# Will this change to a Trainium2 kernel pass its check?

The kernel runs 3 model parts in a row (bertl, mixerl, mpt1b) on the 8 cores of one Trainium2 chip. It is written with Tile and Bass and kept as a source tree under src/, which a build step joins into one file. The check builds it, runs it in the instruction-level simulator with the race detector on, and compares the outputs with a reference. The source before the change passes.

## The change

~~~diff
--- a/src/bertl/attention.py
+++ b/src/bertl/attention.py
@@ -38,9 +38,10 @@
         weave([lambda t=t: first.tile(t) for t in range(TT)], fillers + self._values(0, 1))
         first.negate()
         second.tile(0)
-        emit(*self._values(2), lambda: first.place(0, 6), *self._values(3), lambda: first.place(1, 7), *self._values(4))
+        emit(*self._values(2), lambda: first.place(0, 0), lambda: first.place(1, 1), *self._values(3, 4))
         weave(self._weights(0, Banks(arena, [6])), [lambda t=t: second.tile(t) for t in range(1, TT)])
         k.stream.free(3)
+        k.exchange.open()
         second.negate()
         two = Banks(arena, [4, 6])
         units = self._weights(1, two)
--- a/src/bertl/ffn.py
+++ b/src/bertl/ffn.py
@@ -24,8 +24,9 @@
         self.w_down = [self.k.stream.take(f"wdown{j}") for j in range(4)]
     def down_other(self, name, banks=None):
         self.sets[name].down_other(self.w_down, banks or self.banks)
-    def down_own(self, name, sum_banks, banks=None):
+    def down_own(self, name, sum_banks, banks=None, act_only=False):
         part = self.sets[name]
+        part.act_only = act_only
         return part.down_own(self.w_down, banks or self.banks, "bdown", sum_banks, part.hT)
     def add_back(self, name, total):
         self.sets[name].add_back(total)
--- a/src/bertl/layer.py
+++ b/src/bertl/layer.py
@@ -9,25 +9,26 @@
 def start(k):
     attention = Attention(k)
     attention.transposes()
-    k.consts.make_columns(Banks(k.arena, [0, 1]))
+    k.consts.make_table(0, 0)
     k.consts.scale_columns("bq", PAIRS, SCALE)
     attention.projections()
     mpt1b_norm.prepare(k)
-    mixerl_tokens.prepare(k)
     attention.run()
-    k.stream.hold()
     parts = proj.begin(k)
-    k.rows.spread(Banks(k.arena, (0, 1, 2, 3)))
-    k.warm.run(4, 0)
+    k.consts.make_table(1, 3)
+    k.rows.spread(("gm0", "bm0", "gt", "bt"), Banks(k.arena, (0, 1, 2, 3)))
+    k.warm.run(8, 0)
     hT, rest = proj.run(k, attention, parts)
     ffn = Ffn(k)
     ffn.share("kept", hT)
     ffn.up("kept", 0)
     ffn.share("rest", rest.to_features())
     ffn.up("kept", 1)
-    k.stream.issue(2)
+    mixerl_tokens.load(k)
+    k.stream.issue(6)
     ffn.take_down()
     ffn.down_other("kept")
+    mixerl_tokens.prepare(k)
     total = ffn.down_own("kept", (0, 1))
     ffn.add_back("kept", total)
     return *rows(k, "kept", total), ffn
--- a/src/bertl/load_x.py
+++ b/src/bertl/load_x.py
@@ -7,14 +7,15 @@
     x, block, xs = k.ins["bertl_x"], pid // 4, []
     for t in range(TT):
         tile = k.arena.sb(f"xs{t}", [P, D], BF16)
-        load(k, k.tc.alloc_semaphore(f"xs{t}"), tile, [(tile[:], x[bass.ds(block * BLOCK + t * P, P), :])])
+        load(k, k.tc.alloc_semaphore(f"xs{t}"), [tile], [(tile[:], x[bass.ds(block * BLOCK + t * P, P), :])])
         xs.append(tile)
     k.put(xs=xs)
-def load_own(k, pid):
-    x = k.ins["bertl_x"]
-    for name, rows, pieces in (("x_kept", KEPT, KEPT_PIECES), ("x_rest", REST, REST_PIECES)):
+def load_own(k, pid, tile, pieces):
+    x, tiles, pieces = k.ins["bertl_x"], [tile], list(pieces)
+    for name, rows, places in (("x_kept", KEPT, KEPT_PIECES), ("x_rest", REST, REST_PIECES)):
         tile = k.arena.sb(name, [rows, D], BF16)
-        parts = [(tile[first : first + n, :], rows_of_one(x, n, base, pid)) for first, n, base in pieces]
-        load(k, k.tc.alloc_semaphore(name), tile, parts)
+        pieces += [(tile[first : first + n, :], rows_of_one(x, n, base, pid)) for first, n, base in places]
+        tiles.append(tile)
         k.put(**{name: tile})
+    load(k, k.tc.alloc_semaphore("own"), tiles, pieces)
 
--- a/src/bertl/out.py
+++ b/src/bertl/out.py
@@ -3,16 +3,16 @@
 from src.common.norm import RowStats, gain_bias_rows
 from src.common.outputs import RowsOut
 from src.common.tokens import KEPT, KEPT_PIECES, REST, REST_PIECES
-def rows(k, name, total):
+def rows(k, name, total, act=True):
     count, pieces = {"kept": (KEPT, KEPT_PIECES), "rest": (REST, REST_PIECES)}[name]
     stats = RowStats(k, count, 2)
     for h in range(2):
         stats.add(total.half(h))
-    stats.finish(EPS, shift=True)
+    stats.finish(EPS, shift=act)
     y = k.arena.sb(f"y_{name}", [P, D], BF16)
     halves = [slice(h * CHUNK, (h + 1) * CHUNK) for h in range(2)]
     stats.normalize(y[:count, halves[0]], total.half(0))
-    stats.normalize_act(y[:count, halves[1]], total.half(1))
+    (stats.normalize_act if act else stats.normalize)(y[:count, halves[1]], total.half(1))
     gain, bias = k.rows["gm0"], k.rows["bm0"]
     for cols in halves:
         gain_bias_rows(k, y[:count, cols], y[:count, cols], gain[:count, cols], bias[:count, cols])
--- a/src/bertl/plan.py
+++ b/src/bertl/plan.py
@@ -17,8 +17,7 @@
     Buf("mixR", KT * REST * 2, "b.proj", "b.proj"),
     Buf("x_kept", D * 2, "b.load", "b.proj"),
     Buf("x_rest", D * 2, "b.load", "b.proj"),
-    Buf("bo", D * 2, "b.load", "b.proj"),
-    Buf("n_kept", D * 2, "b.proj", "b.proj"),
+        Buf("n_kept", D * 2, "b.proj", "b.proj"),
     Buf("n_rest", D * 2, "b.proj", "b.up"),
     *(Buf(f"hT_{n}", KT * t * 2, "b.proj", last) for n, t, last in SETS),
     *(Buf(f"other_{n}", KT * t * 2, "b.attn", last) for n, t, last in SETS),
@@ -26,7 +25,7 @@
     *(Buf(f"back_{n}", KT * t * 2, "b.proj", last) for n, t, last in SETS),
     *(Buf(f"{f}_{n}", KT * t * 2, "b.down", last) for n, t, last in SETS for f in ("forth", "zT")),
     *(Buf(n, D * 2, "b.proj", "m.up") for n in ("gm0", "bm0")),
-    Buf("packed_rows", 4 * D * 2, "b.load", "b.proj"),
+    Buf("packed_rows", 5 * D * 2, "b.load", "b.proj"),
     Buf("y_kept", D * 2, "b.out", "m.up"),
     Buf("y_rest", D * 2, "m.join", "m.up"),
 ]
--- a/src/bertl/proj.py
+++ b/src/bertl/proj.py
@@ -14,7 +14,7 @@
     def begin(self):
         k, rows, x = self.k, self.rows, self.k.take(f"x_{self.name}")
         for ps, cols in zip(self.ps, HALVES):
-            k.nc.tensor.matmul(ps[:rows], lhsT=k.consts.ones[0:1, :rows], rhs=k.consts.singles["bo"][0:1, cols], start=True, stop=False)
+            k.nc.tensor.matmul(ps[:rows], lhsT=k.consts.ones[0:1, :rows], rhs=k.rows.single("bo", cols), start=True, stop=False)
             k.nc.tensor.matmul(ps[:rows], lhsT=k.consts.ident[:rows, :rows], rhs=x[:rows, cols], start=False, stop=False)
     def project(self, mix, w):
         for ps, cols in zip(self.ps, HALVES):
--- a/src/common/arrival.py
+++ b/src/common/arrival.py
@@ -1,3 +1,23 @@
+class Sends:
+    def __init__(self, k):
+        self.k, self.sem, self.count = k, k.tc.alloc_semaphore("sent"), 0
+    def arrival(self):
+        self.count += 1
+        return self.k.tc.alloc_semaphore(f"arrived{self.count}", fresh=True)
+    def section(self, increments, tiles, releases=()):
+        return Send(self.k, self.sem, increments, tiles, releases)
+class Send:
+    def __init__(self, k, sem, increments, tiles, releases):
+        self.k, self.releases = k, releases
+        self.critical = k.tc.tile_critical(done={(sem, increments): [*tiles, *releases]})
+    def __enter__(self):
+        self.critical.__enter__()
+        pool = self.k.nc.gpsimd
+        if self.releases:
+            pool.clobber_nop([pool.lower_ap(t[:]) for t in self.releases])
+        return pool
+    def __exit__(self, *exc):
+        return self.critical.__exit__(*exc)
 class Arrival:
     def __init__(self, sem, count, tile):
         self.sem, self.count, self.tile = sem, count, tile
--- a/src/common/consts.py
+++ b/src/common/consts.py
@@ -1,24 +1,24 @@
 from concourse import masks
 from src.common.dims import ALU, BF16, F32, P
 from src.common.stream import load
-COLUMN_GROUPS = (
-    ("bq", "bertl_b_q", 2),
-    ("bk", "bertl_b_k", 2),
-    ("bv", "bertl_b_v", 2),
-    ("ga", "bertl_g_a", 8),
-    ("ba", "bertl_b_a", 8),
-    ("bup", "bertl_b_up", 16),
-    ("bdown", "bertl_b_down", 8),
-    ("btu", "mixerl_b_tu0", 4),
-    ("gc", "mixerl_g_c0", 8),
-    ("bc", "mixerl_b_c0", 8),
-    ("cup", "mixerl_b_c0up", 16),
-    ("cdown", "mixerl_b_c0down", 8),
-    ("gm", "mpt1b_g_m", 16),
+TABLES = (
+    (("bq", "bertl_b_q", 2), ("bk", "bertl_b_k", 2), ("bv", "bertl_b_v", 2)),
+    (
+        ("ga", "bertl_g_a", 8),
+        ("ba", "bertl_b_a", 8),
+        ("bup", "bertl_b_up", 16),
+        ("bdown", "bertl_b_down", 8),
+        ("btu", "mixerl_b_tu0", 4),
+        ("gc", "mixerl_g_c0", 8),
+        ("bc", "mixerl_b_c0", 8),
+        ("cup", "mixerl_b_c0up", 16),
+        ("cdown", "mixerl_b_c0down", 8),
+        ("gm", "mpt1b_g_m", 16),
+    ),
 )
 class Consts:
     def __init__(self, k):
-        self.k, self.where, self.tables, self.singles = k, {}, [], {}
+        self.k, self.where, self.tables, self.raw = k, {}, {}, {}
         nc, arena = k.nc, k.arena
         self.ident = arena.sb("ident", [P, P], BF16)
         masks.make_identity(nc, self.ident[:])
@@ -26,31 +26,20 @@
         nc.vector.memset(self.ones[:], 1.0)
         self.minus_half = arena.sb("minus_half", [P, 1], F32)
         nc.gpsimd.memset(self.minus_half[:], -0.5)
-    def load_columns(self):
-        tables, at = [], 0
-        for name, source, n in COLUMN_GROUPS:
-            if not tables or at + n > P:
-                tables.append([])
-                at = 0
-            tables[-1].append((name, source, n, at))
+    def load_table(self, t, engine):
+        rows, pieces, at = self.k.arena.sb("col_rows", [P, P], BF16, part=t * P * 2), [], 0
+        for name, source, n in TABLES[t]:
+            pieces.append((rows[at : at + n, :], self.k.ins[source][:].rearrange("(k p) -> k p", p=P)))
+            self.where[name] = (t, at)
             at += n
-        self.raw = []
-        for t, groups in enumerate(tables):
-            rows = self.k.arena.sb("col_rows", [P, P], BF16, part=t * P * 2)
-            pieces = []
-            for name, source, n, at in groups:
-                pieces.append((rows[at : at + n, :], self.k.ins[source][:].rearrange("(k p) -> k p", p=P)))
-                self.where[name] = (t, at)
-            load(self.k, self.k.tc.alloc_semaphore(f"columns{t}"), rows, pieces, self.k.nc.scalar)
-            self.raw.append((rows, groups[-1][3] + groups[-1][2]))
-    def make_columns(self, banks):
-        nc = self.k.nc
-        for t, (rows, used) in enumerate(self.raw):
-            ps = banks.tile([P, P], BF16, "col")
-            nc.tensor.transpose(ps[:, :used], rows[:used, :], self.ident[:used, :used])
-            table = self.k.arena.sb(f"col_table{t}", [P, P], F32)
-            nc.vector.tensor_copy(table[:, :used], ps[:, :used])
-            self.tables.append(table)
+        load(self.k, self.k.tc.alloc_semaphore(f"columns{t}"), [rows], pieces, engine)
+        self.raw[t] = (rows, at)
+    def make_table(self, t, bank):
+        rows, used = self.raw[t]
+        ps = self.k.arena.ps(bank, [P, P], BF16, "col")
+        self.k.nc.tensor.transpose(ps[:, :used], rows[:used, :], self.ident[:used, :used])
+        self.tables[t] = self.k.arena.sb(f"col_table{t}", [P, P], F32)
+        self.k.nc.vector.tensor_copy(self.tables[t][:, :used], ps[:, :used])
     def scale_columns(self, name, count, factor):
         t, at = self.where[name]
         view = self.tables[t][:, at : at + count]
@@ -58,8 +47,4 @@
     def column(self, name, k=0):
         t, at = self.where[name]
         return self.tables[t][:, at + k : at + k + 1]
-    def load_single(self, name, source):
-        tile = self.k.arena.sb(name, [1, self.k.ins[source].shape[0]], BF16)
-        load(self.k, self.k.tc.alloc_semaphore(f"row_{name}"), tile, [(tile[:], self.k.ins[source][:].unsqueeze(0))])
-        self.singles[name] = tile
 
--- a/src/common/exchange.py
+++ b/src/common/exchange.py
@@ -3,16 +3,12 @@
 ARRIVALS = 2 * CORES
 class Exchange:
     def __init__(self, k):
-        self.k, self.count = k, 0
+        self.k = k
     def _broadcast(self, out, src, releases, **word):
-        tc, pool = self.k.tc, self.k.nc.gpsimd
-        arrived = tc.alloc_semaphore(f"arrived{self.count}", fresh=True)
-        sent = tc.alloc_semaphore(f"sent{self.count}", fresh=True)
-        self.count += 1
-        with tc.tile_critical(done={(sent, pool.remote_dma_broadcast_local_sem_inc): [src[0], out[0], *releases]}):
-            if releases:
-                pool.clobber_nop([pool.lower_ap(t[:]) for t in releases])
-            pool.remote_dma_broadcast_einops(out[1], src[1], remote_sem=arrived, local_sem=sent, **word)
+        sends = self.k.sends
+        arrived = sends.arrival()
+        with sends.section(self.k.nc.gpsimd.remote_dma_broadcast_local_sem_inc, [src[0], out[0]], releases) as pool:
+            pool.remote_dma_broadcast_einops(out[1], src[1], remote_sem=arrived, local_sem=sends.sem, **word)
         return Arrival(arrived, ARRIVALS, out[0])
     def open(self):
         arena = self.k.arena
--- a/src/common/outputs.py
+++ b/src/common/outputs.py
@@ -5,7 +5,7 @@
     def __init__(self, k, name, count, width, out, pieces):
         self.out, self.pieces = out, pieces
         self.every = k.nc.dram_tensor(f"{name}_every", [CORES, count, width], BF16)
-        self.root = ToRoot(k, name, self.every)
+        self.root = ToRoot(k, self.every)
     def send(self, tile, rows):
         self.root.send(self.every, tile, rows)
     def store(self):
--- a/src/common/pair.py
+++ b/src/common/pair.py
@@ -3,17 +3,13 @@
 ENGINES = 16
 class Pair:
     def __init__(self, k):
-        self.k, self.count = k, 0
+        self.k = k
     def swap(self, out, src, releases=()):
-        tc, pool = self.k.tc, self.k.nc.gpsimd
-        arrived = tc.alloc_semaphore(f"pair_arrived{self.count}", fresh=True)
-        sent = tc.alloc_semaphore(f"pair_sent{self.count}", fresh=True)
-        self.count += 1
-        with tc.tile_critical(done={(sent, ENGINES): [src, out, *releases]}):
-            if releases:
-                pool.clobber_nop([pool.lower_ap(t[:]) for t in releases])
+        sends = self.k.sends
+        arrived = sends.arrival()
+        with sends.section(ENGINES, [src, out], releases) as pool:
             for arm in pool.switch_core_id(n=ARMS):
                 pid, routing_id, mask = route(arm, rank_of(arm) ^ 1, ENGINES)
-                pool.remote_dma(out[:], src[:], arrived, sent, pid, routing_id, mask)
+                pool.remote_dma(out[:], src[:], arrived, sends.sem, pid, routing_id, mask)
         return Arrival(arrived, ENGINES, out)
 
--- a/src/common/root.py
+++ b/src/common/root.py
@@ -4,16 +4,15 @@
 from src.common.dims import CORES
 ENGINES = 8
 class ToRoot:
-    def __init__(self, k, name, buffer):
+    def __init__(self, k, buffer):
         self.k, self.buffer = k, buffer
-        self.arrived = k.tc.alloc_semaphore(f"{name}_arrived", fresh=True)
-        self.sent = k.tc.alloc_semaphore(f"{name}_sent", fresh=True)
+        self.arrived = k.sends.arrival()
     def send(self, slots, tile, source):
-        pool = self.k.nc.gpsimd
-        with self.k.tc.tile_critical(done={(self.sent, ENGINES): [tile, self.buffer[:]]}):
+        sends = self.k.sends
+        with sends.section(ENGINES, [tile, self.buffer[:]]) as pool:
             for arm in pool.switch_core_id(n=ARMS):
                 pid, routing_id, mask = route(arm, 0, ENGINES)
-                pool.remote_dma(slots[rank_of(arm)], source, self.arrived, self.sent, pid, routing_id, mask)
+                pool.remote_dma(slots[rank_of(arm)], source, self.arrived, sends.sem, pid, routing_id, mask)
     def stores(self, stores):
         sync = self.k.nc.sync
         for arm in self.k.tc.SwitchCoreId([mybir.EngineType.SP], n=ARMS):
--- a/src/common/rows.py
+++ b/src/common/rows.py
@@ -1,16 +1,16 @@
 from src.common.dims import BF16, CHUNK, F32, P
-from src.common.stream import load
 class Rows:
     def __init__(self, k, sources):
         self.k, self.sources, self.tiles = k, sources, {}
-    def load(self):
-        k = self.k
-        self.packed = k.arena.sb("packed_rows", [1, len(self.sources), 1024], BF16)
-        pieces = [(self.packed[:, i, :], k.ins[s][:].unsqueeze(0)) for i, s in enumerate(self.sources.values())]
-        load(k, k.tc.alloc_semaphore("packed_rows"), self.packed, pieces)
-    def spread(self, banks):
+    def pieces(self):
+        self.packed = self.k.arena.sb("packed_rows", [1, len(self.sources), 1024], BF16)
+        return self.packed, [(self.packed[:, i, :], self.k.ins[s][:].unsqueeze(0)) for i, s in enumerate(self.sources.values())]
+    def single(self, name, cols):
+        return self.packed[:, list(self.sources).index(name), cols]
+    def spread(self, names, banks):
         nc = self.k.nc
-        for i, name in enumerate(self.sources):
+        for name in names:
+            i = list(self.sources).index(name)
             tile = self.tiles[name] = self.k.arena.sb(name, [P, 1024], BF16)
             for h in range(2):
                 cols, ps = slice(h * CHUNK, (h + 1) * CHUNK), banks.tile([P, CHUNK], F32, "row")
--- a/src/common/state.py
+++ b/src/common/state.py
@@ -8,6 +8,7 @@
     scratch: object = None
     consts: object = None
     stream: object = None
+    sends: object = None
     exchange: object = None
     pair: object = None
     rows: object = None
--- a/src/common/stream.py
+++ b/src/common/stream.py
@@ -9,9 +9,9 @@
     name: str
     shape: tuple
     pieces: tuple
-def load(k, sem, tile, pieces, engine=None, after=None):
+def load(k, sem, tiles, pieces, engine=None, after=None):
     engine = engine or k.nc.sync
-    with k.tc.tile_critical(done={(sem, DMA_INC * len(pieces)): [tile]}) as section:
+    with k.tc.tile_critical(done={(sem, DMA_INC * len(pieces)): tiles}) as section:
         for out, source in pieces:
             engine.dma_start(out=out, in_=source).then_inc(sem, DMA_INC)
     if after is not None:
@@ -29,7 +29,7 @@
         while count and self.free_slots and self.issued < len(self.loads):
             one, slot = self.loads[self.issued], self.free_slots.popleft()
             tile = self.k.arena.sb(f"ring{slot}", one.shape, BF16)
-            load(self.k, self.sems[slot], tile, [(tile[where], source) for where, source in one.pieces], after=self.gate)
+            load(self.k, self.sems[slot], [tile], [(tile[where], source) for where, source in one.pieces], after=self.gate)
             self.tiles[self.issued], self.gate = tile, None
             self.used.append(slot)
             self.issued += 1
--- a/src/mixerl/channels.py
+++ b/src/mixerl/channels.py
@@ -37,6 +37,7 @@
     shared.down_other(w, banks)
     total = shared.down_own(w, banks, "cdown", (0, 1))
     shared.add_back(total)
+    k.warm.run(9, 2)
     k.stream.free(4)
     y1 = k.arena.sb("y1", [KEPT, D], BF16)
     stats = RowStats(k, KEPT, 2)
--- a/src/mixerl/plan.py
+++ b/src/mixerl/plan.py
@@ -5,9 +5,9 @@
 from src.common.tokens import KEPT, KEPT_PIECES, rows_of_all
 BUFS = [
     *(Buf(n, D * 2, "b.proj", "m.norm") for n in ("gt", "bt")),
-    Buf("btd", 2, "b.load", "m.join"),
-    Buf("wtd", 4 * 768 * 2, "b.load", "b.attn"),
-    Buf("wtd_own", 4 * 768 * 2, "b.load", "m.tokens"),
+    Buf("btd", 2, "b.up", "m.join"),
+    Buf("wtd", 4 * 768 * 2, "b.up", "b.down"),
+    Buf("wtd_own", 4 * 768 * 2, "b.down", "m.tokens"),
     Buf("h0", D * 2, "m.norm", "m.tokens"),
     Buf("h0A", D * 2, "b.attn", "m.tokens"),
     Buf("gT", 4 * P * 2, "m.tokens", "m.tokens"),
--- a/src/mixerl/tokens.py
+++ b/src/mixerl/tokens.py
@@ -15,13 +15,13 @@
     tile = k.arena.sb("h2_other", [P, D // P, KEPT], BF16)
     k.put(h2_other=tile)
     return tile
-def load(k, pid):
-    raw = k.arena.sb("wtd", [P, HT, 768], BF16)
-    stream_load(k, k.tc.alloc_semaphore("wtd"), raw, [(raw[:], k.ins["mixerl_w_td0"].rearrange("(k p) n -> p k n", p=P))])
+def load(k):
+    raw, pid = k.arena.sb("wtd", [P, HT, 768], BF16), k.nc.sync.partition_id()
     bias = k.arena.sb("btd", [KEPT, 1], BF16)
     column = k.ins["mixerl_b_td0"][:].unsqueeze(1)
     pieces = [(bias[first : first + n, :], rows_of_one(column, n, base, pid)) for first, n, base in KEPT_PIECES]
-    stream_load(k, k.tc.alloc_semaphore("btd"), bias, pieces)
+    pieces.append((raw[:], k.ins["mixerl_w_td0"].rearrange("(k p) n -> p k n", p=P)))
+    stream_load(k, k.tc.alloc_semaphore("wtd"), [raw, bias], pieces)
     k.put(wtd_raw=raw, btd=bias)
 def prepare(k):
     nc, arena = k.nc, k.arena
--- a/src/mpt1b/layer.py
+++ b/src/mpt1b/layer.py
@@ -12,7 +12,7 @@
     banks = Banks(k.arena, (4, 5, 6, 7, 2, 3))
     hid = mlp.up(k, folded.w, arrival.tile, banks)
     pick = k.take("pick")
-    images = [ToRoot(k, f"y2_{c}", k.nc.dram_tensor(f"y2_image{c}", [TOKENS, CHUNK], BF16)) for c in range(CHUNKS)]
+    images = [ToRoot(k, k.nc.dram_tensor(f"y2_image{c}", [TOKENS, CHUNK], BF16)) for c in range(CHUNKS)]
     w = [k.stream.take(f"tdown{j}") for j in range(4)]
     waiting = []
     for c in range(CHUNKS):
--- a/src/schedule.py
+++ b/src/schedule.py
@@ -3,6 +3,7 @@
 from src.bertl import plan as bertl_plan
 from src.bertl.out import rows as bertl_rows
 from src.common.arena import Banks, Buf, open_arena
+from src.common.arrival import Sends
 from src.common.consts import Consts
 from src.common.dims import CHUNK_BYTES
 from src.common.exchange import Exchange
@@ -22,12 +23,12 @@
 from src.mpt1b import plan as mpt1b_plan
 SLOTS, LATE_SLOTS = 14, 4
 LATE_FROM = "b.out"
-ROWS = {"gm0": "bertl_g_m", "bm0": "bertl_b_m", "gt": "mixerl_g_t0", "bt": "mixerl_b_t0"}
+ROWS = {"bo": "bertl_b_o", "gm0": "bertl_g_m", "bm0": "bertl_b_m", "gt": "mixerl_g_t0", "bt": "mixerl_b_t0"}
 def common_bufs():
     first, last = STAGES[0], STAGES[-1]
     bufs = [Buf(f"ring{i}", CHUNK_BYTES, first, last) for i in range(SLOTS)]
     bufs += [Buf(f"ring{SLOTS + i}", CHUNK_BYTES, LATE_FROM, last) for i in range(LATE_SLOTS)]
-    bufs += [Buf("ident", 256, first, last), Buf("ones", 256, first, last), Buf("zeros", 1024, first, last), Buf("opening", 64, first, last), Buf("col_rows", 512, first, first), Buf("minus_half", 4, first, last)]
+    bufs += [Buf("ident", 256, first, last), Buf("ones", 256, first, last), Buf("zeros", 1024, first, last), Buf("opening", 64, first, last), Buf("col_rows", 512, first, "b.proj"), Buf("minus_half", 4, first, last)]
     bufs += [Buf("col_table0", 512, first, last), Buf("col_table1", 512, first, last)]
     return bufs
 def run(tc, ins, outs):
@@ -35,23 +36,21 @@
     bufs = common_bufs() + bertl_plan.BUFS + mixerl_plan.BUFS + mpt1b_plan.BUFS
     with open_arena(tc, bufs, STAGES) as arena, tc.tile_pool(name="scratch", bufs=4) as scratch, tc.manual_schedule(engines=ENGINES):
         k.arena, k.scratch = arena, scratch
-        k.exchange, k.pair, k.warm = Exchange(k), Pair(k), Warm(k)
+        k.sends, k.exchange, k.pair, k.warm = Sends(k), Exchange(k), Pair(k), Warm(k)
         k.stream = Stream(k, bertl_plan.loads(k) + mixerl_plan.loads(k) + mpt1b_plan.loads(k), SLOTS, LATE_SLOTS)
         loads(k)
         layers(k)
 def loads(k):
     k.consts, k.rows = Consts(k), Rows(k, ROWS)
-    k.consts.load_columns()
-    k.exchange.open()
+    k.consts.load_table(0, k.nc.scalar)
     pid = k.nc.sync.partition_id()
     load_x.load_block(k, pid)
     k.stream.issue(3)
-    k.consts.load_single("bo", "bertl_b_o")
-    k.rows.load()
-    load_x.load_own(k, pid)
-    k.stream.issue(6)
-    mixerl_tokens.load(k, pid)
-    k.stream.issue()
+    load_x.load_own(k, pid, *k.rows.pieces())
+    k.stream.issue(2)
+    k.consts.load_table(1, k.nc.sync)
+    k.stream.issue(8)
+    k.stream.hold()
 def layers(k):
     y, kept_out, ffn = bertl.start(k)
     k.stream.add_late()
@@ -62,26 +61,24 @@
     ffn.ups_done()
     ffn.down_other("rest")
     arrival = mixerl_tokens.mix(k, arrival)
-    total = ffn.down_own("rest", (6, 7), Banks(k.arena, (2, 3, 4, 5)))
+    total = ffn.down_own("rest", (6, 7), Banks(k.arena, (2, 3, 4, 5)), act_only=True)
     ffn.add_back("rest", total)
+    k.warm.run(5, 1)
     k.stream.free(4)
     arrival.wait(k.nc.gpsimd)
     kept_out.send(y, y[:KEPT, :])
     def after_join(join):
-        k.stream.issue(4, join)
-        y_rest, rest_out = bertl_rows(k, "rest", total)
+        k.stream.issue(after=join)
+        y_rest, rest_out = bertl_rows(k, "rest", total, act=False)
         rest_out.send(y_rest, y_rest[:REST, :])
         kept_out.store()
         rest_out.store()
-        k.stream.issue(2)
     folded = Folded(k)
     fillers = [lambda: folded.fold(range(4)), lambda: folded.fold(range(4, 8))]
     y1, stats, y1_out = mixerl.channel_mix(k, y, arrival, after_join, fillers)
     def after_gather(arrival):
         arrival.wait(k.nc.gpsimd)
         y1_out.send(y1, y1[:, :])
-        arrival.wait(k.nc.sync)
-        k.stream.issue()
         y1_out.store()
     mpt1b.run(k, y1, stats, folded, after_gather)
 
~~~

## Review

The change merges send semaphores into one, moves loads, moves exchange.open into the attention, and shifts buffer lifetimes. In which order does schedule.py allocate the arena, loads and layers before the change, and where does it call stream.issue?

~~~text
$ cat -n src/schedule.py | sed -n '1,80p'
1	from src.bertl import layer as bertl
2	from src.bertl import load_x
3	from src.bertl import plan as bertl_plan
4	from src.bertl.out import rows as bertl_rows
5	from src.common.arena import Banks, Buf, open_arena
6	from src.common.consts import Consts
7	from src.common.dims import CHUNK_BYTES
8	from src.common.exchange import Exchange
9	from src.common.order import ENGINES
10	from src.common.pair import Pair
11	from src.common.rows import Rows
12	from src.common.stages import STAGES
13	from src.common.state import Kernel
14	from src.common.stream import Stream
15	from src.common.tokens import KEPT, REST
16	from src.common.warm import Warm
17	from src.mixerl import layer as mixerl
18	from src.mixerl import plan as mixerl_plan
19	from src.mixerl import tokens as mixerl_tokens
20	from src.mpt1b import layer as mpt1b
21	from src.mpt1b.mlp import Folded
22	from src.mpt1b import plan as mpt1b_plan
23	SLOTS, LATE_SLOTS = 14, 4
24	LATE_FROM = "b.out"
25	ROWS = {"gm0": "bertl_g_m", "bm0": "bertl_b_m", "gt": "mixerl_g_t0", "bt": "mixerl_b_t0"}
26	def common_bufs():
27	    first, last = STAGES[0], STAGES[-1]
28	    bufs = [Buf(f"ring{i}", CHUNK_BYTES, first, last) for i in range(SLOTS)]
29	    bufs += [Buf(f"ring{SLOTS + i}", CHUNK_BYTES, LATE_FROM, last) for i in range(LATE_SLOTS)]
30	    bufs += [Buf("ident", 256, first, last), Buf("ones", 256, first, last), Buf("zeros", 1024, first, last), Buf("opening", 64, first, last), Buf("col_rows", 512, first, first), Buf("minus_half", 4, first, last)]
31	    bufs += [Buf("col_table0", 512, first, last), Buf("col_table1", 512, first, last)]
32	    return bufs
33	def run(tc, ins, outs):
34	    k = Kernel(tc, ins, outs)
35	    bufs = common_bufs() + bertl_plan.BUFS + mixerl_plan.BUFS + mpt1b_plan.BUFS
36	    with open_arena(tc, bufs, STAGES) as arena, tc.tile_pool(name="scratch", bufs=4) as scratch, tc.manual_schedule(engines=ENGINES):
37	        k.arena, k.scratch = arena, scratch
38	        k.exchange, k.pair, k.warm = Exchange(k), Pair(k), Warm(k)
39	        k.stream = Stream(k, bertl_plan.loads(k) + mixerl_plan.loads(k) + mpt1b_plan.loads(k), SLOTS, LATE_SLOTS)
40	        loads(k)
41	        layers(k)
42	def loads(k):
43	    k.consts, k.rows = Consts(k), Rows(k, ROWS)
44	    k.consts.load_columns()
45	    k.exchange.open()
46	    pid = k.nc.sync.partition_id()
47	    load_x.load_block(k, pid)
48	    k.stream.issue(3)
49	    k.consts.load_single("bo", "bertl_b_o")
50	    k.rows.load()
51	    load_x.load_own(k, pid)
52	    k.stream.issue(6)
53	    mixerl_tokens.load(k, pid)
54	    k.stream.issue()
55	def layers(k):
56	    y, kept_out, ffn = bertl.start(k)
57	    k.stream.add_late()
58	    k.stream.issue(3)
59	    arrival = mixerl_tokens.scatter(k, y)
60	    ffn.up("rest", 0)
61	    ffn.up("rest", 1)
62	    ffn.ups_done()
63	    ffn.down_other("rest")
64	    arrival = mixerl_tokens.mix(k, arrival)
65	    total = ffn.down_own("rest", (6, 7), Banks(k.arena, (2, 3, 4, 5)))
66	    ffn.add_back("rest", total)
67	    k.stream.free(4)
68	    arrival.wait(k.nc.gpsimd)
69	    kept_out.send(y, y[:KEPT, :])
70	    def after_join(join):
71	        k.stream.issue(4, join)
72	        y_rest, rest_out = bertl_rows(k, "rest", total)
73	        rest_out.send(y_rest, y_rest[:REST, :])
74	        kept_out.store()
75	        rest_out.store()
76	        k.stream.issue(2)
77	    folded = Folded(k)
78	    fillers = [lambda: folded.fold(range(4)), lambda: folded.fold(range(4, 8))]
79	    y1, stats, y1_out = mixerl.channel_mix(k, y, arrival, after_join, fillers)
80	    def after_gather(arrival):
~~~

schedule.py imports Banks, Buf and open_arena from arena.py, which places the tiles. How does arena.py assign addresses to Bufs, what does a lifetime of stages do, and how are the PSUM banks handed out?

~~~text
$ cat -n src/common/arena.py | sed -n '1,59p'
1	from contextlib import contextmanager
2	from dataclasses import dataclass
3	import concourse.bass as bass
4	from src.common.dims import BANK, P
5	ALIGN = 64
6	SBUF_BYTES = 192 * 1024
7	@dataclass(frozen=True)
8	class Buf:
9	    name: str
10	    bytes: int
11	    first: str
12	    last: str
13	def pack(bufs, stages, limit=SBUF_BYTES):
14	    order = {s: i for i, s in enumerate(stages)}
15	    placed, offsets = [], {}
16	    for b in sorted(bufs, key=lambda b: (-(order[b.last] - order[b.first]), -b.bytes)):
17	        lo, hi = order[b.first], order[b.last]
18	        assert lo <= hi, b
19	        size = -(-b.bytes // ALIGN) * ALIGN
20	        taken = sorted((o, o + n) for o, n, f, l in placed if f <= hi and lo <= l)
21	        at = 0
22	        for start, end in taken:
23	            if at + size <= start:
24	                break
25	            at = max(at, end)
26	        assert at + size <= limit, f"SBUF plan is full: {b} at {at}; {report(placed, stages)}"
27	        assert b.name not in offsets, b.name
28	        placed.append((at, size, lo, hi))
29	        offsets[b.name] = at
30	    return offsets
31	def report(placed, stages):
32	    return {s: sum(n for _, n, f, l in placed if f <= i <= l) for i, s in enumerate(stages)}
33	class Arena:
34	    def __init__(self, sbuf, psum, bufs, stages):
35	        self.sbuf, self.psum = sbuf, psum
36	        self.sizes = {b.name: b.bytes for b in bufs}
37	        self.offsets = pack(bufs, stages)
38	        self.top = max(self.offsets[n] + self.sizes[n] for n in self.sizes)
39	    def sb(self, name, shape, dtype, part=0):
40	        size = 1
41	        for n in shape[1:]:
42	            size *= n
43	        size *= 4 if "32" in str(dtype) else 2
44	        assert part + size <= self.sizes[name], (name, part + size, self.sizes[name])
45	        return self.sbuf.tile(list(shape), dtype, offset=self.offsets[name] + part, name=name)
46	    def ps(self, bank, shape, dtype, name="ps"):
47	        return self.psum.tile(list(shape), dtype, offset=bank * BANK, name=f"{name}{bank}")
48	class Banks:
49	    def __init__(self, arena, banks, step=1):
50	        self.arena, self.banks, self.step, self.at = arena, banks, step, 0
51	    def tile(self, shape, dtype, name="ps"):
52	        bank = self.banks[self.at % len(self.banks)]
53	        self.at += 1
54	        return self.arena.ps(bank, shape, dtype, name)
55	@contextmanager
56	def open_arena(tc, bufs, stages):
57	    with tc.tile_pool(name="arena", bufs=1) as sbuf:
58	        with tc.tile_pool(name="banks", bufs=1, space=bass.MemoryType.PSUM) as psum:
59	            yield Arena(sbuf, psum, bufs, stages)
~~~

schedule.py also imports Stream from stream.py, whose load signature the change alters. How do hold, gate, issue, free and take work on the ring slots and their semaphores?

~~~text
$ cat -n src/common/stream.py | sed -n '1,54p'
1	from collections import deque
2	from dataclasses import dataclass
3	from concourse import mybir
4	from src.common.dims import BF16
5	DMA_INC = 16
6	WAIT = mybir.DependencyInfo(mybir.DependencyClass.Sync, mybir.DependencyReason.DATA)
7	@dataclass(frozen=True)
8	class Load:
9	    name: str
10	    shape: tuple
11	    pieces: tuple
12	def load(k, sem, tile, pieces, engine=None, after=None):
13	    engine = engine or k.nc.sync
14	    with k.tc.tile_critical(done={(sem, DMA_INC * len(pieces)): [tile]}) as section:
15	        for out, source in pieces:
16	            engine.dma_start(out=out, in_=source).then_inc(sem, DMA_INC)
17	    if after is not None:
18	        k.tc.add_manual_dep(section, after.ins.name, WAIT)
19	class Stream:
20	    def __init__(self, k, loads, slots, late):
21	        self.k, self.loads = k, list(loads)
22	        self.sems = [k.tc.alloc_semaphore(f"slot{i}") for i in range(slots + late)]
23	        self.free_slots, self.late = deque(range(slots)), range(slots, slots + late)
24	        self.used, self.tiles = deque(), {}
25	        self.issued = self.taken = 0
26	        self.held, self.gate = False, None
27	    def issue(self, count=99, after=None):
28	        self.gate = after
29	        while count and self.free_slots and self.issued < len(self.loads):
30	            one, slot = self.loads[self.issued], self.free_slots.popleft()
31	            tile = self.k.arena.sb(f"ring{slot}", one.shape, BF16)
32	            load(self.k, self.sems[slot], tile, [(tile[where], source) for where, source in one.pieces], after=self.gate)
33	            self.tiles[self.issued], self.gate = tile, None
34	            self.used.append(slot)
35	            self.issued += 1
36	            count -= 1
37	    def take(self, name):
38	        assert self.loads[self.taken].name == name, (self.loads[self.taken].name, name)
39	        tile = self.tiles[self.taken]
40	        self.taken += 1
41	        return tile
42	    def ahead(self, name):
43	        return next(self.tiles[i] for i in range(self.taken, self.issued) if self.loads[i].name == name)
44	    def free(self, count=1):
45	        for _ in range(count):
46	            self.free_slots.append(self.used.popleft())
47	        if not self.held:
48	            self.issue()
49	    def add_late(self):
50	        self.free_slots.extend(self.late)
51	        if not self.held:
52	            self.issue()
53	    def hold(self):
54	        self.held = True
~~~

In attention.py the place banks 6 and 7 become 0 and 1 and exchange.open moves in. Which banks are live around the changed line?

~~~text
$ cat -n src/bertl/attention.py | sed -n '1,71p'
1	from src.bertl import ffn
2	from src.bertl.config import HEADS, PAIRS, TT
3	from src.bertl.mix import MixHead, transpose_mix
4	from src.bertl.qkv import Values, project_qk, qk_buffers, transpose_x
5	from src.bertl.scores import Maxima, weight_units
6	from src.common.arena import Banks
7	from src.common.dims import BF16, CORES, KT, P
8	from src.common.order import emit, weave
9	from src.common.tokens import BLOCK, KEPT, REST, RUN
10	from src.mixerl import tokens as mixerl_tokens
11	class Attention:
12	    def __init__(self, k):
13	        self.k, self.bufs, self.values = k, qk_buffers(k), Values(k)
14	        self.single, self.heads = Banks(k.arena, [6, 7]), {}
15	    def transposes(self):
16	        self.xT = transpose_x(self.k, self.k.take("xs"), Banks(self.k.arena, [2, 3, 4, 5]))
17	    def projections(self):
18	        take = self.k.stream.take
19	        self.w = {"k": take("wk"), "q": take("wq"), "v": take("wv")}
20	        for name in "kq":
21	            for i in range(2):
22	                self._project(name, 0, i, True)
23	    def _project(self, name, pair, i, both=False):
24	        project_qk(self.k, self.xT, self.w[name], self.bufs, pair, name, i, self.single, both)
25	    def _values(self, *tiles):
26	        return [lambda t=t: self.values.tile(self.xT, self.w["v"], t, self.single) for t in tiles]
27	    def _weights(self, head, banks):
28	        pair, odd = divmod(head, 2)
29	        pt = self.k.arena.sb(f"pt{odd}", [P, TT, BLOCK], BF16)
30	        self.heads[head] = MixHead(self.k, pt, self.values.v, head, self.mix, odd)
31	        return weight_units(self.k, self.bufs, pair, odd, pt, banks)
32	    def run(self):
33	        k, arena = self.k, self.k.arena
34	        self.mix = arena.sb("mix", [P, TT, HEADS * 64], BF16)
35	        three = Banks(arena, [0, 2, 4])
36	        first, second = (Maxima(k, self.bufs, pair, three) for pair in range(PAIRS))
37	        fillers = [lambda name=name, i=i: self._project(name, 1, i) for name in "kq" for i in range(2)]
38	        weave([lambda t=t: first.tile(t) for t in range(TT)], fillers + self._values(0, 1))
39	        first.negate()
40	        second.tile(0)
41	        emit(*self._values(2), lambda: first.place(0, 6), *self._values(3), lambda: first.place(1, 7), *self._values(4))
42	        weave(self._weights(0, Banks(arena, [6])), [lambda t=t: second.tile(t) for t in range(1, TT)])
43	        k.stream.free(3)
44	        second.negate()
45	        two = Banks(arena, [4, 6])
46	        units = self._weights(1, two)
47	        emit(*units[:2])
48	        second.place(0, 2)
49	        second.place(1, 3)
50	        weave(units[2:], self.heads[0].units())
51	        weave(self._weights(2, two), self.heads[1].units())
52	        units = self._weights(3, two)
53	        emit(*units[:2])
54	        mixT = arena.sb("mixT", [P, PAIRS, CORES, RUN], BF16)
55	        transpose_mix(k, self.mix, mixT, 0, 2)
56	        weave(units[2:], self.heads[2].units())
57	        emit(*self.heads[3].units())
58	        transpose_mix(k, self.mix, mixT, 1, 3)
59	        self.own = arena.sb("mixA", [P, CORES, PAIRS, RUN], BF16)
60	        releases = [mixerl_tokens.receive_channels(k), *ffn.receive(k)]
61	        k.exchange.opened.wait(k.nc.gpsimd)
62	        self.arrival = k.exchange.all_to_all((self.own, self.own[:]), (mixT, mixT[:]), "R p k S c -> S p R k c", releases)
63	    def spread(self):
64	        nc, arena = self.k.nc, self.k.arena
65	        kept, rest = arena.sb("mixK", [P, KT, KEPT], BF16), arena.sb("mixR", [P, KT, REST], BF16)
66	        at = self.own[:].rearrange("p (b g) k c -> p b (g k) c", b=2)
67	        self.arrival.wait(nc.vector, nc.scalar)
68	        nc.vector.tensor_copy(out=kept[:, :, :RUN], in_=at[:, 0])
69	        nc.vector.tensor_copy(out=kept[:, :, RUN:], in_=at[:, 1, :, : KEPT - RUN])
70	        nc.scalar.copy(out=rest[:], in_=at[:, 1, :, KEPT - RUN :])
71	        return kept, rest
~~~

attention.py shows Maxima using banks 0, 2 and 4, while the changed place(0, 0) and place(1, 1) come after second.tile(0). How many banks does one Maxima tile cover, and what does place read and write?

~~~text
$ cat -n src/bertl/scores.py | sed -n '1,43p'
1	from concourse import mybir
2	from src.bertl.config import HALF, HD, TT
3	from src.common.dims import ACT, ALU, BF16, F32, P
4	def head_views(bufs, pair, odd):
5	    q, kk = bufs["qo" if odd else "qe", pair], bufs["ko" if odd else "ke", pair]
6	    own = slice(HD, P) if odd else slice(0, HD)
7	    wide = slice(0, P) if odd else slice(0, HD + 1)
8	    extra = slice(0, 1) if odd else slice(HD, HD + 1)
9	    return q, kk, own, wide, extra
10	class Maxima:
11	    def __init__(self, k, bufs, pair, banks):
12	        self.k, self.bufs, self.pair, self.banks = k, bufs, pair, banks
13	        self.top = k.scratch.tile([P, 2, TT], F32, name="row_max")
14	    def tile(self, t):
15	        nc = self.k.nc
16	        ps = [self.banks.tile([P, 2, 512], F32, "s") for _ in range(2)]
17	        for i in range(2):
18	            for odd in (0, 1):
19	                q, kk, own, _, _ = head_views(self.bufs, self.pair, odd)
20	                cols = slice(i * HALF, (i + 1) * HALF)
21	                nc.tensor.matmul(ps[odd][:, i, :HALF], lhsT=q[own, t * P : (t + 1) * P], rhs=kk[own, cols], start=True, stop=True)
22	        for odd in (0, 1):
23	            nc.vector.tensor_reduce(out=self.top[:, odd, t : t + 1], in_=ps[odd][:, :, :HALF], axis=mybir.AxisListType.XY, op=ALU.max)
24	    def negate(self):
25	        self.neg = self.k.scratch.tile([P, 2, TT], BF16, name="row_neg")
26	        self.k.nc.vector.tensor_scalar_mul(self.neg[:], self.top[:], -1.0)
27	    def place(self, odd, bank):
28	        k = self.k
29	        q, _, _, _, extra = head_views(self.bufs, self.pair, odd)
30	        ps = k.arena.ps(bank, [P, TT * P], BF16, "m")
31	        for t in range(TT):
32	            k.nc.tensor.transpose(ps[extra, t * P : (t + 1) * P], self.neg[:, odd, t : t + 1], k.consts.ident[:])
33	        k.nc.vector.tensor_copy(out=q[extra, :], in_=ps[extra, :])
34	def weight_units(k, bufs, pair, odd, out, banks):
35	    nc = k.nc
36	    q, kk, _, wide, _ = head_views(bufs, pair, odd)
37	    def unit(t):
38	        ps = banks.tile([P, 2, 512], F32, "st")
39	        for i in range(2):
40	            cols = slice(i * HALF, (i + 1) * HALF)
41	            nc.tensor.matmul(ps[:, i, :HALF], lhsT=kk[wide, t * P : (t + 1) * P], rhs=q[wide, cols], start=True, stop=True)
42	        nc.scalar.activation(out=out[:, t, :].rearrange("p (i n) -> p i n", i=2), in_=ps[:, :, :HALF], func=ACT.Exp)
43	    return [lambda t=t: unit(t) for t in range(TT)]
~~~

schedule.py showed that the exchange is opened in loads before the change. What do exchange.open and the broadcasts write, wait for and release in the old exchange.py?

~~~text
$ cat -n src/common/exchange.py | sed -n '1,25p'
1	from src.common.arrival import Arrival
2	from src.common.dims import BF16, CORES, P
3	ARRIVALS = 2 * CORES
4	class Exchange:
5	    def __init__(self, k):
6	        self.k, self.count = k, 0
7	    def _broadcast(self, out, src, releases, **word):
8	        tc, pool = self.k.tc, self.k.nc.gpsimd
9	        arrived = tc.alloc_semaphore(f"arrived{self.count}", fresh=True)
10	        sent = tc.alloc_semaphore(f"sent{self.count}", fresh=True)
11	        self.count += 1
12	        with tc.tile_critical(done={(sent, pool.remote_dma_broadcast_local_sem_inc): [src[0], out[0], *releases]}):
13	            if releases:
14	                pool.clobber_nop([pool.lower_ap(t[:]) for t in releases])
15	            pool.remote_dma_broadcast_einops(out[1], src[1], remote_sem=arrived, local_sem=sent, **word)
16	        return Arrival(arrived, ARRIVALS, out[0])
17	    def open(self):
18	        arena = self.k.arena
19	        out, src = (arena.sb("opening", [P, CORES, 2], BF16, part=i * CORES * 4) for i in range(2))
20	        self.k.nc.gpsimd.memset(src[:], 0.0)
21	        self.opened = self.all_to_all((out, out[:]), (src, src[:]), "R p S c -> S p R c")
22	    def all_to_all(self, out, src, pattern, releases=()):
23	        return self._broadcast(out, src, releases, rearrange=pattern)
24	    def all_gather(self, out, src, pattern, releases=()):
25	        return self._broadcast(out, src, releases, repeat=pattern)
~~~

stream.py showed free re-issuing at once unless held, and hold moves to the end of loads in the change. Which loads does the old bertl plan list, and which lifetimes do its buffers have?

~~~text
$ cat -n src/bertl/plan.py | sed -n '1,36p'
1	from src.bertl.config import HEADS, HV, TT, UNIT_TILES
2	from src.common.arena import Buf
3	from src.common.dims import D, KT
4	from src.common.loads import deep_chunks, interleaved, wide_chunks
5	from src.common.tokens import BLOCK, KEPT, REST
6	SETS = (("kept", KEPT, "b.down"), ("rest", REST, "b.rest"))
7	BUFS = [
8	    *(Buf(f"xs{t}", D * 2, "b.load", "b.load") for t in range(TT)),
9	    Buf("xT", KT * BLOCK * 2, "b.load", "b.attn"),
10	    *(Buf(f"{n}{i}", BLOCK * 2, "b.load", "b.attn") for n in ("qe", "qo", "ke", "ko") for i in range(2)),
11	    Buf("v", TT * HEADS * HV * 2, "b.load", "b.attn"),
12	    *(Buf(f"pt{i}", TT * BLOCK * 2, "b.attn", "b.attn") for i in range(2)),
13	    Buf("mix", TT * 256 * 2, "b.qkv", "b.attn"),
14	    Buf("mixT", 2 * BLOCK * 2, "b.attn", "b.proj"),
15	    Buf("mixA", 2 * BLOCK * 2, "b.load", "b.proj"),
16	    Buf("mixK", KT * KEPT * 2, "b.proj", "b.proj"),
17	    Buf("mixR", KT * REST * 2, "b.proj", "b.proj"),
18	    Buf("x_kept", D * 2, "b.load", "b.proj"),
19	    Buf("x_rest", D * 2, "b.load", "b.proj"),
20	    Buf("bo", D * 2, "b.load", "b.proj"),
21	    Buf("n_kept", D * 2, "b.proj", "b.proj"),
22	    Buf("n_rest", D * 2, "b.proj", "b.up"),
23	    *(Buf(f"hT_{n}", KT * t * 2, "b.proj", last) for n, t, last in SETS),
24	    *(Buf(f"other_{n}", KT * t * 2, "b.attn", last) for n, t, last in SETS),
25	    *(Buf(f"hid_{n}{i}", UNIT_TILES * t * 2, "b.proj", last) for n, t, last in SETS for i in range(2)),
26	    *(Buf(f"back_{n}", KT * t * 2, "b.proj", last) for n, t, last in SETS),
27	    *(Buf(f"{f}_{n}", KT * t * 2, "b.down", last) for n, t, last in SETS for f in ("forth", "zT")),
28	    *(Buf(n, D * 2, "b.proj", "m.up") for n in ("gm0", "bm0")),
29	    Buf("packed_rows", 4 * D * 2, "b.load", "b.proj"),
30	    Buf("y_kept", D * 2, "b.out", "m.up"),
31	    Buf("y_rest", D * 2, "m.join", "m.up"),
32	]
33	def loads(k):
34	    ins = k.ins
35	    first = [interleaved(f"w{n}", ins[f"bertl_w_{n}"]) for n in ("k", "q", "v")]
36	    return first + wide_chunks("wo", ins["bertl_w_o"]) + wide_chunks("wup", ins["bertl_w_up"]) + deep_chunks("wdown", ins["bertl_w_down"])
~~~

arena.py showed that pack separates buffers only by stage ranges, and the change moves btd, wtd and wtd_own to later stages. The pack function orders stages by a list taken from stages.py. Which stages are there?

~~~text
$ cat -n src/common/stages.py | sed -n '1,20p'
1	STAGES = (
2	    "b.load",
3	    "b.qkv",
4	    "b.attn",
5	    "b.proj",
6	    "b.up",
7	    "b.down",
8	    "b.out",
9	    "m.norm",
10	    "b.late",
11	    "m.tokens",
12	    "b.rest",
13	    "m.join",
14	    "m.up",
15	    "m.down",
16	    "t.norm",
17	    "t.up",
18	    "t.down",
19	    "t.out",
20	)
~~~

The lines read show separate fresh sent semaphores before the change and, in the diff, one sent semaphore without fresh for all sends. What do the pages say about a semaphore shared by several DMA completions?

~~~text
$ grep -rnE 'tile_critical|fresh|semaphore.*(race|shared|ambig|outstanding|several)|race detector' docs
(library or docs, not printed)
~~~

The docs grep pointed to 02-tile.md from line 118 on critical sections and handshakes. What does done with a semaphore and count promise when two sections share that semaphore?

~~~text
$ cat -n docs/trainium-docs/programming-models/02-tile.md | sed -n '116,186p'
(library or docs, not printed)
~~~

02-tile.md answered that done values count from the section's entry and an increment waits for the earlier section's count, so a shared sent serialises sends locally. The diff puts make_table(1, 3) and rows.spread on banks 0 to 3 behind proj.begin. Which banks does proj.begin hold in proj.py until proj.run, and which columns, rows and ring slots does proj.run use and free?

~~~text
$ cat -n src/bertl/proj.py | sed -n '1,48p'
1	from src.bertl.config import EPS
2	from src.common.dims import BF16, CHUNK, D, F32, KT, P
3	from src.common.loads import ROWS
4	from src.common.norm import RowStats
5	from src.common.tokens import KEPT, REST
6	from src.common.transpose import to_features
7	HALVES = [slice(h * CHUNK, (h + 1) * CHUNK) for h in range(2)]
8	class Part:
9	    def __init__(self, k, name, banks, places):
10	        self.k, self.name, self.places = k, name, places
11	        self.rows = {"kept": KEPT, "rest": REST}[name]
12	        self.stats = RowStats(k, self.rows, 2)
13	        self.ps = [k.arena.ps(b, [P, CHUNK], F32, "o") for b in banks]
14	    def begin(self):
15	        k, rows, x = self.k, self.rows, self.k.take(f"x_{self.name}")
16	        for ps, cols in zip(self.ps, HALVES):
17	            k.nc.tensor.matmul(ps[:rows], lhsT=k.consts.ones[0:1, :rows], rhs=k.consts.singles["bo"][0:1, cols], start=True, stop=False)
18	            k.nc.tensor.matmul(ps[:rows], lhsT=k.consts.ident[:rows, :rows], rhs=x[:rows, cols], start=False, stop=False)
19	    def project(self, mix, w):
20	        for ps, cols in zip(self.ps, HALVES):
21	            for kt in range(KT):
22	                self.k.nc.tensor.matmul(ps[: self.rows], lhsT=mix[:, kt, : self.rows], rhs=w[kt // ROWS][:, kt % ROWS, cols], start=False, stop=kt == KT - 1)
23	            self.stats.add(ps[: self.rows])
24	    def normalize(self):
25	        self.stats.finish(EPS, shift=True)
26	        self.n = self.k.arena.sb(f"n_{self.name}", [P, D], BF16)
27	        self.stats.normalize(self.n[: self.rows, HALVES[0]], self.ps[0][: self.rows])
28	        self.stats.normalize_act(self.n[: self.rows, HALVES[1]], self.ps[1][: self.rows])
29	    def to_features(self):
30	        hT = self.k.arena.sb(f"hT_{self.name}", [P, KT, self.rows], BF16)
31	        to_features(self.k, hT, self.n, self.rows, self.places, "ga", "ba")
32	        return hT
33	def begin(k):
34	    parts = [Part(k, "kept", (4, 5), (0, 1)), Part(k, "rest", (6, 7), (2, 3))]
35	    for part in parts:
36	        part.begin()
37	    return parts
38	def run(k, attention, parts):
39	    w = [k.stream.take("wo0.0"), k.stream.take("wo0.1")]
40	    kept, rest = parts
41	    mix_kept, mix_rest = attention.spread()
42	    kept.project(mix_kept, w)
43	    kept.normalize()
44	    rest.project(mix_rest, w)
45	    hT = kept.to_features()
46	    rest.normalize()
47	    k.stream.free(2)
48	    return hT, rest
~~~

proj.begin holds banks 4 to 7. stream.py showed that take needs an earlier issue, and the change drops two later issues of schedule.py. Which lines of src/ issue, free, take or look ahead in the stream, or add late slots?

~~~text
$ grep -rnE 'stream\.(issue|free|take|ahead|add_late|hold)|self\.take\(|wide_chunks\(|deep_chunks\(|warm\.run' src
src/mpt1b/layer.py:9:    k.warm.run(12, 3)
src/mpt1b/layer.py:16:    w = [k.stream.take(f"tdown{j}") for j in range(4)]
src/mpt1b/mlp.py:13:            w = {a: self.k.stream.ahead(f"tup0.{a}") for a in UP_ORDER}
src/mpt1b/mlp.py:23:        k.stream.take(f"tup0.{a}")
src/mpt1b/mlp.py:30:    k.stream.free(len(w))
src/mpt1b/plan.py:23:    up = wide_chunks("tup", k.ins["mpt1b_w_up"])
src/mpt1b/plan.py:24:    return [up[a] for a in UP_ORDER] + deep_chunks("tdown", k.ins["mpt1b_w_down"], DOWN_ROWS)
src/bertl/proj.py:39:    w = [k.stream.take("wo0.0"), k.stream.take("wo0.1")]
src/bertl/proj.py:47:    k.stream.free(2)
src/bertl/layer.py:18:    k.stream.hold()
src/bertl/layer.py:21:    k.warm.run(4, 0)
src/bertl/layer.py:28:    k.stream.issue(2)
src/bertl/plan.py:36:    return first + wide_chunks("wo", ins["bertl_w_o"]) + wide_chunks("wup", ins["bertl_w_up"]) + deep_chunks("wdown", ins["bertl_w_down"])
src/bertl/attention.py:18:        take = self.k.stream.take
src/bertl/attention.py:43:        k.stream.free(3)
src/bertl/ffn.py:14:        self.w_up = [k.stream.take(f"wup{u}.{a}") for u in range(2) for a in range(2)]
src/bertl/ffn.py:22:        self.k.stream.free(4)
src/bertl/ffn.py:24:        self.w_down = [self.k.stream.take(f"wdown{j}") for j in range(4)]
src/schedule.py:48:    k.stream.issue(3)
src/schedule.py:52:    k.stream.issue(6)
src/schedule.py:54:    k.stream.issue()
src/schedule.py:57:    k.stream.add_late()
src/schedule.py:58:    k.stream.issue(3)
src/schedule.py:67:    k.stream.free(4)
src/schedule.py:71:        k.stream.issue(4, join)
src/schedule.py:76:        k.stream.issue(2)
src/schedule.py:84:        k.stream.issue()
src/common/loads.py:5:def wide_chunks(name, weight, width=1024):
src/common/loads.py:10:def deep_chunks(name, weight, rows=ROWS):
src/mixerl/tokens.py:53:    w = k.stream.take("wtu")
src/mixerl/tokens.py:60:    k.stream.free()
src/mixerl/plan.py:34:        + wide_chunks("cup", ins["mixerl_w_c0up"])
src/mixerl/plan.py:35:        + deep_chunks("cdown", ins["mixerl_w_c0down"])
src/mixerl/channels.py:30:    w = [k.stream.take(f"cup{u}.{a}") for u in range(2) for a in range(2)]
src/mixerl/channels.py:35:    k.stream.free(4)
src/mixerl/channels.py:36:    w = [k.stream.take(f"cdown{j}") for j in range(4)]
src/mixerl/channels.py:40:    k.stream.free(4)
~~~

The stream lines show the take order. Are the shared sent semaphore, the moved opening and the new lifetimes ordered?

## Verdict

1. The change shares one sent semaphore, opens the exchange during attention, merges loads, moves wtd to b.up and holds the stream early.
2. Sent: separate semaphores kept waits apart before. 02-tile.md says sections may share a listed semaphore: values count from entry and an increment waits for the previous section's count. Arrival semaphores stay separate and fresh.
3. Opening: it releases no tile; attention.py line 61 still waits for it before mixA is written. plan.py keeps mixA from b.load to b.proj.
4. Ring: issue(3), issue(2) and issue(8) put loads 0 to 12 in 13 slots. One free slot plus 3 and 2 freed gives 6 for issue(6); late slots take three more. At the join 18 - 8 = 10 slots are free for the remaining tup and tdown loads (likely 4 each). Takes follow issues.
5. Memory: wtd may reuse packed_rows (last b.proj), read by spread and begin beforehand; prepare comes before the late ring loads.
6. PSUM: second.tile(0) takes banks 2 and 4, so place may use 0 and 1. proj.begin holds 4 to 7; table 1 takes 3. The warm banks 0, 1 and 2 hold no total still to be read.
7. The heaviest risk is the shared semaphore with remote sends inside switch arms. Its serialisation rests on the documentation, not on generated instructions, so it stays partly open, but likely holds.

Forecast: passes.

## The check

~~~text
tile_stack_bertl_mixerl_mpt1b.py: 42 modules, 1396 lines
Relative error of output 0 in the simulator: 4.709e-03
Relative error of output 1 in the simulator: 5.954e-03
Relative error of output 2 in the simulator: 6.782e-03
1 passed
~~~

## What the pass rests on

The check passed, so the order of prepare behind down_other in layer.py and the stage range of wtd came out consistent. Does order.py list the Pool engine among the engines of the manual schedule, and which others?

~~~text
$ grep -rnE . src/common/order.py
1:from concourse import mybir
2:ENGINES = {
3:    mybir.EngineType.PE,
4:    mybir.EngineType.Activation,
5:    mybir.EngineType.DVE,
6:    mybir.EngineType.Pool,
7:    mybir.EngineType.SP,
8:}
9:def emit(*units):
10:    for u in units:
11:        u()
12:def weave(main, filler, every=1, first=0):
13:    filler = list(filler)
14:    for i, unit in enumerate(main):
15:        unit()
16:        if i >= first and (i - first) % every == every - 1 and filler:
17:            filler.pop(0)()
18:    for unit in filler:
19:        unit()
~~~

The diff puts mixerl_tokens.load ahead of ffn.down_other and mixerl_tokens.prepare behind it. Does the installed layer.py show that order, so that the reads of wtd by gpsimd stand behind the pair swap of forth_kept?

~~~text
$ cat -n src/bertl/layer.py | sed -n '1,34p'
1	from src.bertl import proj
2	from src.bertl.attention import Attention
3	from src.bertl.config import PAIRS, SCALE
4	from src.bertl.ffn import Ffn
5	from src.bertl.out import rows
6	from src.common.arena import Banks
7	from src.mixerl import tokens as mixerl_tokens
8	from src.mpt1b import norm as mpt1b_norm
9	def start(k):
10	    attention = Attention(k)
11	    attention.transposes()
12	    k.consts.make_table(0, 0)
13	    k.consts.scale_columns("bq", PAIRS, SCALE)
14	    attention.projections()
15	    mpt1b_norm.prepare(k)
16	    attention.run()
17	    parts = proj.begin(k)
18	    k.consts.make_table(1, 3)
19	    k.rows.spread(("gm0", "bm0", "gt", "bt"), Banks(k.arena, (0, 1, 2, 3)))
20	    k.warm.run(8, 0)
21	    hT, rest = proj.run(k, attention, parts)
22	    ffn = Ffn(k)
23	    ffn.share("kept", hT)
24	    ffn.up("kept", 0)
25	    ffn.share("rest", rest.to_features())
26	    ffn.up("kept", 1)
27	    mixerl_tokens.load(k)
28	    k.stream.issue(6)
29	    ffn.take_down()
30	    ffn.down_other("kept")
31	    mixerl_tokens.prepare(k)
32	    total = ffn.down_own("kept", (0, 1))
33	    ffn.add_back("kept", total)
34	    return *rows(k, "kept", total), ffn
~~~

arena.py line 45 places tiles by an explicit offset in one pool. What do the Tile pages say about a tile placed on bytes of an earlier tile of that pool which still has later users?

~~~text
$ grep -rnE 'offset=|waiting for tile slot|overlap.*tile|release.*last use' docs/trainium-docs/programming-models/02-tile.md
(library or docs, not printed)
~~~

arena.py's pack places long ranges first and then larger sizes. Which lines of the changed plan carry wtd, forth and the other b.up or b.down buffers?

~~~text
$ grep -rnE '"b\.(up|down)"' src
src/bertl/plan.py:6:SETS = (("kept", KEPT, "b.down"), ("rest", REST, "b.rest"))
src/bertl/plan.py:21:    Buf("n_rest", D * 2, "b.proj", "b.up"),
src/bertl/plan.py:26:    *(Buf(f"{f}_{n}", KT * t * 2, "b.down", last) for n, t, last in SETS for f in ("forth", "zT")),
src/common/stages.py:6:    "b.up",
src/common/stages.py:7:    "b.down",
src/mixerl/plan.py:8:    Buf("btd", 2, "b.up", "m.join"),
src/mixerl/plan.py:9:    Buf("wtd", 4 * 768 * 2, "b.up", "b.down"),
src/mixerl/plan.py:10:    Buf("wtd_own", 4 * 768 * 2, "b.down", "m.tokens"),
~~~

The plan lines show wtd from b.up to b.down in mixerl/plan.py line 9, and 02-tile.md says an overlapping tile's first write waits for the earlier tiles' last use. Does ending the range at b.up make forth_kept wait for prepare behind its own swap?

The last stage of wtd keeps its bytes apart from forth_kept. In layer.py wtd is loaded on line 27, down_other writes and swaps forth_kept on line 30, and prepare reads wtd on gpsimd on line 31. With wtd ending at b.up, pack likely places both at its lowest gap. The first write of forth_kept then waits for the gpsimd copies of prepare, which stand behind the swap in the manual Pool order, while the swap needs forth_kept. This is a cycle of waits, likely found by Tile's scheduler at the build.

~~~diff
--- a/src/mixerl/plan.py
+++ b/src/mixerl/plan.py
@@ -6,7 +6,7 @@
 BUFS = [
     *(Buf(n, D * 2, "b.proj", "m.norm") for n in ("gt", "bt")),
     Buf("btd", 2, "b.up", "m.join"),
-    Buf("wtd", 4 * 768 * 2, "b.up", "b.down"),
+    Buf("wtd", 4 * 768 * 2, "b.up", "b.up"),
     Buf("wtd_own", 4 * 768 * 2, "b.down", "m.tokens"),
     Buf("h0", D * 2, "m.norm", "m.tokens"),
     Buf("h0A", D * 2, "b.attn", "m.tokens"),
~~~

Likely a deadlock at the build: Tile's scheduler should report instructions waiting for tile slots or releases, with forth_kept waiting for wtd; no core should run.

~~~text
tile_stack_bertl_mixerl_mpt1b.py: 42 modules, 1396 lines
E   concourse.bass_interp.DeadlockException: Deadlock detected!
E   Tile forth_kept_3424 (needed by I-3442, InstTensorCopy from src/common/mlp.py:40) is waiting for a slot of tag 'offset=117888 bytes=1536 bufs=1 align_bytes=32' of pool 'arena' (bufs=1); live tiles on the bytes of that tag's free slots: wtd_3379.
E   Tile dn4_3533 (needed by I-3534, InstMatmult from src/common/linear.py:5) is waiting for a slot of tag 'offset=8192 bytes=2048 bufs=1 align_bytes=32' of pool 'banks' (bufs=1); all of that tag's slots are held by dn4_3425.
E   If the tiles on a line above must be live at the same time, raise bufs= for their tag or give some of them another tag.
E   If tiles on the same bytes must be live at the same time, give one of them other bytes, for example with offset= or a larger ring window.
Core 0 deadlocked waiting for tile slot forth_kept_3424 (space=SB, bytes=196608, tag=Some("offset=117888 bytes=1536 bufs=1 align_bytes=32_arena_95")) in I-3442
Core 0 deadlocked waiting for tile slot forth_kept_3424 (space=SB, bytes=196608, tag=Some("offset=117888 bytes=1536 bufs=1 align_bytes=32_arena_95")) in I-3460
Core 0 deadlocked waiting for tile slot dn4_3533 (space=PSUM, bytes=262144, tag=Some("offset=8192 bytes=2048 bufs=1 align_bytes=32_banks_98")) in I-3534
(cores stuck: [0]; every core's waits and its program are in check.log)
1 failed
~~~

## Why

In the passing version, mixerl/plan.py keeps wtd until b.down, the stage where forth_kept begins, so pack gives them separate bytes. bertl/layer.py traces down_other, which writes and swaps forth_kept, before prepare, whose gpsimd copies read wtd and so stand behind the swap in the manual Pool order. Ending wtd at b.up put forth_kept on bytes of wtd at offset 117888, and Tile's scheduler deadlocked at the build with forth_kept waiting while wtd was live; the messages do not print the Pool step. The runs do not isolate the shared sent semaphore, the moved exchange.open or the bank choices. In these runs, with prepare traced behind down_other, the build passed where the plan kept wtd and forth_kept on separate bytes and deadlocked where they shared bytes; before the change, prepare came ahead of down_other.

Read before the verdict: src/schedule.py:1-80, src/common/arena.py:1-59, src/common/stream.py:1-54, src/bertl/attention.py:1-71, src/bertl/scores.py:1-43, src/common/exchange.py:1-25, src/bertl/plan.py:1-36, src/common/stages.py:1-20, docs/trainium-docs/programming-models/02-tile.md:116-186, src/bertl/proj.py:1-48.
